# Will this change to a Trainium2 kernel pass its check?

The kernel runs 3 model parts in a row (w2v, aftf, olmo1) on the 8 cores of one Trainium2 chip. It is written with Tile and Bass and kept as a source tree under src/, which a build step joins into one file. The check builds it, runs it in the instruction-level simulator with the race detector on, and compares the outputs with a reference. The source before the change passes.

## The change

~~~diff
--- a/src/aftf/load.py
+++ b/src/aftf/load.py
@@ -14,11 +14,9 @@
 def positions(K):
     return [blocked(K, "pos", "aftf_pos")]
 def early(K):
-    return [
-        *(folded(K, f"w{n}2", "aftf_w_" + n) for n in "kvq"),
-        folded(K, "wup2", "aftf_w_mup"),
-        blocked(K, "wdn2", "aftf_w_mdown"),
-    ]
+    return [folded(K, f"w{n}2", "aftf_w_" + n) for n in "kvq"]
+def mlp(K):
+    return [folded(K, "wup2", "aftf_w_mup"), blocked(K, "wdn2", "aftf_w_mdown")]
 def late(K):
     return [blocked(K, "wo2", "aftf_w_o")]
 
--- a/src/common/mlp.py
+++ b/src/common/mlp.py
@@ -28,7 +28,7 @@
             s.last(s.act, hid, a[p.vec], a.pair[3])
             banks.give(s.act.tick(nc.scalar.activation(out=out, in_=ps, func=ACTF.Gelu_apprx_tanh, bias=b)))
             yield
-def down(K, s, p, banks, tiles):
+def down(K, s, p, banks, tiles, dve=True):
     nc, a, T = K.nc, K.A, p.T
     w, hid = a[p.wdn], a[p.hid]
     s.pe.wait(*banks.emptied[-1:])
@@ -37,18 +37,18 @@
             ps = banks.take(nr * T)
             for k in range(4):
                 mm = nc.tensor.matmul(ps, lhsT=w[:, k, 128 * j : 128 * j + 128], rhs=hid[:, k, r0 * T : r0 * T + nr * T], start=k == 0, stop=k == 3)
-            e, copy = ((s.dve, nc.vector.tensor_copy), (s.act, nc.scalar.copy))[banks.i % 2]
+            e, copy = (s.dve, nc.vector.tensor_copy) if dve and banks.i % 2 == 0 else (s.act, nc.scalar.copy)
             e.wait(s.pe.tick(mm))
             out = a[f"{p.ps}{j // 4}"]
             s.last(s.pe, w, hid)
             s.last(e, out, a.pair[3])
             banks.give(e.tick(copy(out[:, r0 : r0 + nr, T * (j % 4) : T * (j % 4) + T], ps.rearrange("p (s t) -> p s t", t=T))))
             yield
-def run(K, p, ups=(), downs=(), loads=()):
+def run(K, p, ups=(), downs=(), loads=(), dve=True):
     a = K.A
     with section(K, f"mlp_{p.hid}_{len(ups)}{len(downs)}") as s:
         banks = Banks(K, s)
-        for steps in (up(K, s, p, banks, ups), down(K, s, p, banks, downs)):
+        for steps in (up(K, s, p, banks, ups), down(K, s, p, banks, downs, dve)):
             for _ in steps:
                 if banks.i == 1:
                     K.stream.put(K, s, loads, (s.pe, 1))
--- a/src/common/warm.py
+++ b/src/common/warm.py
@@ -1,9 +1,11 @@
 from src.common.section import section
+def matmuls(K, ps, n):
+    ident = K.A["ident"]
+    for _ in range(n):
+        step = K.nc.tensor.matmul(ps, lhsT=ident[:, :], rhs=ident[:, :].unsqueeze(1).broadcast_to([128, 4, 128]), start=True, stop=True)
+    return step
 def run(K, n):
     with section(K, "warm") as s:
-        ident = K.A["ident"]
-        for _ in range(n):
-            step = K.nc.tensor.matmul(K.A.bank(7)[:, 0:128], lhsT=ident[:, :], rhs=ident[:, :], start=True, stop=True)
-        s.pe.tick(step)
-        s.last(s.pe, ident, K.A.pair[3])
+        s.pe.tick(matmuls(K, K.A.bank(7), n))
+        s.last(s.pe, K.A["ident"], K.A.pair[3])
 
--- a/src/schedule.py
+++ b/src/schedule.py
@@ -28,39 +28,38 @@
     load_(K, "first", load.first(K))
     load.entered(K)
     consts.make(K)
+    load_(K, "late_rows", load.late_rows(K))
     K.read_rank()
     load_(K, "kept", load.kept(K) + load.after(K))
     with exchange.round_of(K, 6, "h0_1", "mixA_d", "mixB_d", "hA_d", "pA_d0", "pA_d1"):
         w2v_enter.run(K)
         gather(K, "h0_1", "h0_s")
-        load.late_columns(K)
-        both = attend.Attend(K, (w2v.A, w2v.B))
-        attend.steps(K, both, 12, qkv.Rest(K, load.second(K)))
+        both, dense = attend.Attend(K, (w2v.A, w2v.B)), qkv.Dense(K)
+        attend.steps(K, both, 12, qkv.Rest(K, load.project(K)))
         scatter(K, "mixA_d", "mixA_s")
-        attend.steps(K, both, 5, kept=attend.FLIPS)
-        project.matmuls(K, A, olmo1_load.vectors(K) + olmo1_load.gate_up(K, "up00", "up01"))
+        attend.steps(K, both, 5, dense, kept=attend.FLIPS)
+        project.matmuls(K, A, load.up(K) + olmo1_load.vectors(K) + olmo1_load.gate_up(K, "up00"))
         project.statistics(K, A)
         project.norm(K, A)
         project.columns(K, A)
         gather(K, "hA_d", "hA_s")
         project.bias(K, A)
         olmo1_load.cast(K)
-        attend.steps(K, both, 7)
+        attend.steps(K, both, 7, dense)
         scatter(K, "mixB_d", "mixB_s")
         tables.load(K, ACTF.Gelu_apprx_tanh)
+        mlp.run(K, A, range(4), loads=load.down(K) + olmo1_load.gate_up(K, "up01", "gate00") + aftf_load.positions(K))
         fold = olmo1_fold.Fold(K, 0)
         olmo1_fold.steps(K, fold, 8)
-        mlp.run(K, A, range(4), loads=load.third(K) + olmo1_load.gate_up(K, "gate00", "gate01") + aftf_load.positions(K) + aftf_load.early(K) + aftf_load.vectors(K))
-        mlp.run(K, A, downs=range(4))
+        mlp.run(K, A, downs=range(4), dve=False)
         scatter(K, "pA_d0", "pA_s0")
-        mlp.run(K, A, downs=range(4, 8))
+        mlp.run(K, A, downs=range(4, 8), dve=False)
         pA = scatter(K, "pA_d1", "pA_s1", later=True)
         project.matmuls(K, B)
         project.statistics(K, B)
         pA()
-        aftf_load.cast(K)
     with exchange.round_of(K, 5, "x1_d", "hB_d", "mix2_d", "h2_d0", "h2_d1"):
-        finish.run(K, A, ("stg2", 0), olmo1_load.gate_up(K, "up11"))
+        finish.run(K, A, ("stg2", 0), olmo1_load.gate_up(K, "gate01") + aftf_load.early(K) + aftf_load.vectors(K))
         enter.run(K, a["yA"])
         project.columns(K, aftf_groups.ENTER)
         x1 = gather(K, "x1_d", "x1_s", later=True)
@@ -73,11 +72,12 @@
         near.flip(K)
         olmo1_fold.steps(K, fold, 4)
         warm.run(K, 20)
-        mix.run(K, aftf_load.late(K))
+        aftf_load.cast(K)
+        mix.run(K, aftf_load.late(K) + aftf_load.mlp(K))
         scatter(K, "mix2_d", "mix2_s")
         olmo1_fold.steps(K, fold)
         mlp.run(K, B, (0, 1))
-        project.matmuls(K, P, olmo1_load.gate_up(K, "up10", "gate10"))
+        project.matmuls(K, P, olmo1_load.gate_up(K, "up10", "up11", "gate10"))
         project.statistics(K, P)
         project.norm(K, P)
         mlp.run(K, B, (2,))
--- a/src/w2v/attend.py
+++ b/src/w2v/attend.py
@@ -26,9 +26,11 @@
         if 0 <= i - 4 < n:
             self.copied.append(copy(K, s, self.todo[i - 4], i - 4, *self.flipped[i - 4]))
         if rest:
-            rest.step(s, i)
+            rest.go(s, i, 0)
         if i < n:
             self.exps.append(weigh(K, s, self.todo[i], i, self.exps[-2:-1], [m for m, _ in self.flipped[i - 4 : i - 3]]))
+        if rest:
+            rest.go(s, i, 1)
         if 0 <= i - 3 < n:
             self.flipped.append(flip(K, s, i - 3, FLIPS[(i - 3) % 2], self.scaled[i - 3], self.copied[-2:-1]))
         if 0 <= i - 1 < n:
--- a/src/w2v/enter.py
+++ b/src/w2v/enter.py
@@ -1,42 +1,44 @@
-from src.common import norms, vectors
+from src.common import norms, vectors, warm
 from src.common.section import section
 from src.common.types import ACTF, ALU
 from src.w2v import qkv
 from src.w2v.config import D, EPS
-from src.w2v.load import BA, EARLY_COLUMNS, GA
+from src.w2v.load import BA, EARLY_COLUMNS, GA, LATE_COLUMNS
 ROWS, X = 80, 5
 GROUPS = ((0, 1), (2, 3), (4,))
 def run(K):
     nc, a, st = K.nc, K.A, K.A["st1"]
     with section(K, "enter_w2v") as s:
-        columns = s.pe.tick(vectors.flip(K, a.bank(7)[:, 0:18], a["rows0"], EARLY_COLUMNS))
+        early, late = a.bank(7)[:, 0:18], a.bank(7)[:, 32:53]
+        vectors.flip(K, early, a["rows0"], EARLY_COLUMNS)
+        columns = s.pe.tick(vectors.flip(K, late, a["rows1"], LATE_COLUMNS))
+        warm.matmuls(K, a.bank(6), 9)
         sums = [sums_of(K, s, t) for t in (3, 4)]
         for t in (0, 1):
             ready = norms.stats(s, nc, a[f"xt{t}"], st[:, t, :])
         for t in (0, 1):
             ready = norms.mean_var(s, nc, st[:, t, :], ready)
-        ready = {0: norms.rstd(s, nc, st[:, 0:2, :], EPS, a["power"][:, 0:2], ready)}
-        two = norms.mean_var(s, nc, st[:, 2, :], norms.stats(s, nc, a["xt2"], st[:, 2, :]))
-        norms.moments(s, nc, st[:, 3, :], D, sums[0])
-        ready[1] = norms.rstd(s, nc, st[:, 2:4, :], EPS, a["power"][:, 0:2], (s.dve, s.dve.n))
-        flipped = [flip(K, s, t, normalize(K, s, t, ready[0])) for t in (0, 1)]
+        first = norms.rstd(s, nc, st[:, 0:2, :], EPS, a["power"][:, 0:2], ready)
+        norms.mean_var(s, nc, st[:, 2, :], norms.stats(s, nc, a["xt2"], st[:, 2, :]))
+        flipped = [flip(K, s, t, normalize(K, s, t, first)) for t in (0, 1)]
         s.dve.wait(columns)
-        s.act.wait(s.dve.tick(nc.vector.tensor_copy(a["vec0"][:, :], a.bank(7)[:, 0:18])))
+        nc.vector.tensor_copy(a["vec1"][:, 0:21], late)
+        s.act.wait(s.dve.tick(nc.vector.tensor_copy(a["vec0"][:, :], early)))
         sc = st[0:ROWS, X, :]
         rows = norms.stats(s, nc, a["xe1"], sc)
         rows = norms.rstd(s, nc, sc, EPS, a["power"][0:ROWS, 0:1], norms.mean_var(s, nc, sc, rows))
         done = {0: emptied(K, s, 0, flipped[-1])}
-        ready[2] = norms.rstd(s, nc, st[:, 4:5, :], EPS, a["power"][:, 0:1], norms.moments(s, nc, st[:, 4, :], D, sums[1]))
-        keys, asked = keys_of(K, s, 0, done[0]), queries_of(K, s, 0)
-        taken = biased(K, s, 0, keys)
+        second = norms.rstd(s, nc, st[:, 2:4, :], EPS, a["power"][:, 0:2], norms.moments(s, nc, st[:, 3, :], D, sums[0]))
         s.dve.wait(rows)
         x = s.dve.tick(norms.normalize(nc, a["xe1"][:, :], a["xe1"][:, :], sc))
+        third = norms.rstd(s, nc, st[:, 4:5, :], EPS, a["power"][:, 0:1], norms.moments(s, nc, st[:, 4, :], D, sums[1]))
+        keys = keys_of(K, s, 0, done[0])
         sent = row_columns(K, s, x)
-        flipped = [flip(K, s, t, normalize(K, s, t, ready[1])) for t in (2, 3)]
+        taken, asked = biased(K, s, 0, keys), queries_of(K, s, 0)
+        flipped = [flip(K, s, t, normalize(K, s, t, second)) for t in (2, 3)]
         stored = [values_of(K, s, t, 6, sent[0]) for t in (0, 1)]
-        last = normalize(K, s, 4, ready[2])
+        last, asked = normalize(K, s, 4, third), asking(K, s, 0, asked)
         done[1] = emptied(K, s, 1, flipped[-1])
-        asked = asking(K, s, 0, asked)
         stored = qkv.valued(K, s, s.act, 0, 2, a.bank(6)[:, 0:256], stored[-1])
         flipped = flip(K, s, 4, last, *done[0])
         keys, more = keys_of(K, s, 1, [taken, *done[1]]), queries_of(K, s, 1, asked)
@@ -48,10 +50,11 @@
         biased(K, s, 2, keys)
         asking(K, s, 2, more)
         qkv.valued(K, s, s.dve, 4, 1, a.bank(6)[:, 0:128], values_of(K, s, 4, 6, stored))
-        s.last(s.pe, a["rows0"], a["ones"], a["ident"], a["xe1"], a["h0_0"], *(a[f"w{n}1"] for n in "qkv"), *(a[f"xt{t}"] for t in range(5)))
+        s.last(s.pe, a["rows0"], a["rows1"], a["ones"], a["ident"], a["xe1"], a["h0_0"], *(a[f"w{n}1"] for n in "qkv"), *(a[f"xt{t}"] for t in range(5)))
         s.last(s.pool, st, a["power"])
         for e in (s.act, s.dve):
             s.last(e, a["h0_0"], a["vec0"], st, *a.pair)
+        s.last(s.dve, a["vec1"])
         s.last(s.act, a["sq"], a["xt3"], a["xt4"])
 def sums_of(K, s, t):
     x, junk, sc = K.A[f"xt{t}"], K.A["sq"][:, 2 * (t % 2) : 2 * (t % 2) + 2, :], K.A["st1"][:, t, :]
--- a/src/w2v/load.py
+++ b/src/w2v/load.py
@@ -1,6 +1,5 @@
 from concourse import bass
 from src.common import vectors
-from src.common.section import section
 from src.common.stream import blocked, folded
 from src.w2v.config import A, B, rows
 GA, BA, BQ, BK = 0, 8, 16, 17
@@ -14,17 +13,14 @@
     t = [(xt[t], xt[t][:, :], x[128 * t : 128 * t + 128, :]) for t in range(5)]
     v = {n: vectors.row(K, "rows0", "w2v_" + n, c) for n, c in EARLY.items()}
     w = {n: folded(K, f"w{n}1", "w2v_w_" + n) for n in "kqv"}
-    return [*t[0:2], v["g_a"], v["b_a"], v["b_k"], v["b_q"], *t[2:4], w["k"], w["q"], w["v"], t[4]]
+    return [*t[0:4], v["g_a"], v["b_a"], v["b_k"], v["b_q"], t[4], w["k"], w["q"], w["v"]]
 def entered(K):
     nc, x, xe = K.nc, K.ins["w2v_x"], K.A["xe1"]
     rank = nc.scalar.partition_id()
     nc.scalar.dma_start(out=xe[0:64, :], in_=x[bass.ds(rank * 64 + 640, 64), :])
     nc.scalar.dma_start(out=xe[64:80, :], in_=x[bass.ds(rank * 16 + 1152, 16), :])
-    for n, c in LATE.items():
-        _, dst, src = vectors.row(K, "rows1", "w2v_" + n, c)
-        nc.scalar.dma_start(out=dst, in_=src)
-    _, dst, src = vectors.row(K, "bo1", "w2v_b_o", 0)
-    nc.scalar.dma_start(out=dst, in_=src)
+def late_rows(K):
+    return [vectors.row(K, "rows1", "w2v_" + n, c) for n, c in LATE.items()] + [vectors.row(K, "bo1", "w2v_b_o", 0)]
 def kept(K):
     out = []
     for g in (A, B):
@@ -34,15 +30,10 @@
     return out
 def after(K):
     return [(K.A["bd1"], K.A["bd1"][:, :], K.ins["w2v_b_down"][:].unsqueeze(0).broadcast_to([96, 1024]))]
-def second(K):
-    return [blocked(K, "wo1", "w2v_w_o"), folded(K, "wup1", "w2v_w_up")]
-def third(K):
+def project(K):
+    return [blocked(K, "wo1", "w2v_w_o")]
+def up(K):
+    return [folded(K, "wup1", "w2v_w_up")]
+def down(K):
     return [blocked(K, "wdn1", "w2v_w_down")]
-def late_columns(K):
-    with section(K, "vectors_w2v") as s:
-        ps = K.A.bank(7)[:, 0:21]
-        s.dve.wait(s.pe.tick(vectors.flip(K, ps, K.A["rows1"], LATE_COLUMNS)))
-        s.dve.tick(K.nc.vector.tensor_copy(K.A["vec1"][:, 0:21], ps))
-        s.last(s.pe, K.A["rows1"], K.A["ones"])
-        s.last(s.dve, K.A["vec1"], K.A.pair[3])
 
--- a/src/w2v/qkv.py
+++ b/src/w2v/qkv.py
@@ -1,3 +1,4 @@
+from src.common import warm
 from src.common.types import ACTF, ALU
 from src.w2v.config import BLOCK
 from src.w2v.load import BK, BQ
@@ -27,55 +28,78 @@
 def parity(cols, odd):
     return cols.rearrange("p (i two) -> p i two", two=2)[:, :, odd]
 class Rest:
-    STEPS = {3: "keys", 4: "more", 5: "values", 6: "queries_b0", 7: "more_values", 8: "flip_values", 9: "queries_b1"}
+    CHUNKS = {2: (1, 1), 3: (2, 1), 4: (1, 0), 5: (1, 1), 6: (1, 1), 7: (1, 1), 8: (1, 1), 9: (1, 1), 10: (1, 1)}
     def __init__(self, K, loads):
-        self.K, self.h0, self.h1, self.marks, self.loads = K, K.A["h0_0"], K.A["h0_1"], [], loads
-    def step(self, s, i):
-        s.pe.wait(*self.marks)
-        if i in self.STEPS:
-            self.s = s
-            self.marks.append(getattr(self, self.STEPS[i])(self.K.A.bank(7)))
+        self.K, self.h0, self.h1, self.marks, self.loads, self.ps = K, K.A["h0_0"], K.A["h0_1"], [], loads, K.A.bank(7)
+        self.pieces = self.all()
+    def go(self, s, i, place):
+        self.s = s
+        if not place:
+            s.pe.wait(*self.marks)
+        n = self.CHUNKS.get(i, (0, 0))[place]
+        for _ in range(n):
+            next(self.pieces)
+        if n:
             s.last(s.pe, self.h0, self.h1, *(self.K.A[f"w{n}1"] for n in "qkv"))
-            s.last(self.marks[-1][0], self.K.A.pair[3])
-    def project(self, ps, w, cols):
-        return self.s.pe.tick(features(self.K, ps, w, cols))
-    def keys(self, ps):
-        full = self.project(ps, "wk1", lambda k: self.h1[:, :, 80 * k : 80 * k + 64])
-        self.K.stream.put(self.K, self.s, self.loads, full)
-        return biased(self.K, self.s, BLOCK, 512, ps, full)
-    def more(self, ps):
-        K, s, kT, b = self.K, self.s, self.K.A["kT"], self.K.A["vec0"][:, BK : BK + 1]
-        self.project(ps[:, 0:128], "wk1", lambda k: self.h1[:, :, 80 * k + 64 : 80 * k + 80])
-        full = self.project(ps[:, 128:320], "wq1", lambda k: self.some(k, 1))
-        s.dve.wait(full)
+            s.last(s.act, self.K.A.pair[3])
+            s.last(s.dve, self.K.A.pair[3])
+    def project(self, ps, w, cols, by):
+        self.s.pe.wait(*self.marks)
+        for k in range(8):
+            step = self.K.nc.tensor.matmul(ps, lhsT=self.K.A[w][:, k, :], rhs=cols(k), start=k == 0, stop=k == 7)
+            if k < 7 and k % by == by - 1:
+                yield
+        self.full = self.s.pe.tick(step)
+    def all(self):
+        K, ps, h0, h1, kT, b = self.K, self.ps, self.h0, self.h1, self.K.A["kT"], self.K.A["vec0"][:, BK : BK + 1]
+        first, rest = (lambda k: h1[:, :, 80 * k : 80 * k + 64]), (lambda k: h1[:, :, 80 * k + 64 : 80 * k + 80])
+        yield from self.project(ps, "wk1", first, 2)
+        K.stream.put(K, self.s, self.loads, self.full)
+        self.marks.append(biased(K, self.s, BLOCK, 512, ps, self.full))
+        yield
+        yield from self.project(ps[:, 0:128], "wk1", rest, 8)
+        yield
+        yield from self.project(ps[:, 128:320], "wq1", lambda k: self.some(k, 1), 8)
+        s = self.s
+        s.dve.wait(self.full)
         s.last(s.dve, kT)
         s.dve.tick(K.nc.vector.tensor_scalar(out=kT[:, BLOCK + 512 : BLOCK + 640], in0=ps[:, 0:128], scalar1=b, scalar2=None, op0=ALU.add))
-        return queries(K, s, "A", 320, 192, ps[:, 128:320], full)
+        self.marks.append(queries(K, s, "A", 320, 192, ps[:, 128:320], self.full))
+        yield
+        yield from self.project(ps[:, 0:320], "wq1", lambda k: parity(h0[:, k, :], 0), 3)
+        self.marks.append(queries(K, self.s, "B", 0, 320, ps[:, 0:320], self.full))
+        yield
+        yield from self.project(ps, "wv1", first, 2)
+        self.transposed(ps, 0, 512)
+        yield
+        yield from self.project(ps[:, 0:128], "wv1", rest, 8)
+        self.transposed(ps[:, 0:128], 512, 128)
+        yield
+        s, vT = self.s, K.A["vT"]
+        s.pe.wait(*self.marks)
+        for t in range(5):
+            step = K.nc.tensor.transpose(K.A.half(7)[:, 128 * t : 128 * t + 128], vT[:, 128 * t : 128 * t + 128], K.A["ident"][:, :])
+        s.last(s.pe, vT, K.A["ident"])
+        s.last(s.act, vT)
+        self.marks.append(valued(K, s, s.act, 5, 5, K.A.half(7)[:, 0:640], s.pe.tick(step)))
+        yield
+        yield from self.project(ps[:, 0:192], "wq1", lambda k: self.some(k, 0), 8)
+        yield
+        yield from self.project(ps[:, 192:320], "wq1", lambda k: h1[:, 6:8, 80 * k : 80 * k + 64], 8)
+        yield
+        yield from self.project(ps[:, 320:448], "wq1", rest, 8)
+        self.marks.append(queries(K, self.s, "B", 320, 448, ps[:, 0:448], self.full))
+        yield
     def some(self, k, odd):
         return self.h1[:, 0:6, 80 * k : 80 * k + 64].rearrange("p r (i two) -> p r i two", two=2)[:, :, :, odd]
-    def values(self, ps):
-        return self.transposed(ps, 0, 512, self.project(ps, "wv1", lambda k: self.h1[:, :, 80 * k : 80 * k + 64]))
-    def more_values(self, ps):
-        ps = ps[:, 0:128]
-        self.vT = self.transposed(ps, 512, 128, self.project(ps, "wv1", lambda k: self.h1[:, :, 80 * k + 64 : 80 * k + 80]))
-        return self.vT
-    def transposed(self, ps, c, n, full):
-        self.s.act.wait(full)
-        return self.s.act.tick(self.K.nc.scalar.copy(self.K.A["vT"][:, c : c + n], ps))
-    def flip_values(self, _):
-        K, ps = self.K, self.K.A.half(7)[:, 0:640]
-        self.s.pe.wait(self.vT)
-        for t in range(5):
-            step = K.nc.tensor.transpose(ps[:, 128 * t : 128 * t + 128], K.A["vT"][:, 128 * t : 128 * t + 128], K.A["ident"][:, :])
-        self.s.last(self.s.pe, K.A["vT"], K.A["ident"])
-        self.s.last(self.s.act, K.A["vT"])
-        return valued(K, self.s, self.s.act, 5, 5, ps, self.s.pe.tick(step))
-    def queries_b0(self, ps):
-        full = self.project(ps[:, 0:320], "wq1", lambda k: parity(self.h0[:, k, :], 0))
-        return queries(self.K, self.s, "B", 0, 320, ps[:, 0:320], full)
-    def queries_b1(self, ps):
-        self.project(ps[:, 0:192], "wq1", lambda k: self.some(k, 0))
-        self.project(ps[:, 192:320], "wq1", lambda k: self.h1[:, 6:8, 80 * k : 80 * k + 64])
-        full = self.project(ps[:, 320:448], "wq1", lambda k: self.h1[:, :, 80 * k + 64 : 80 * k + 80])
-        return queries(self.K, self.s, "B", 320, 448, ps[:, 0:448], full)
+    def transposed(self, ps, c, n):
+        self.s.act.wait(self.full)
+        self.marks.append(self.s.act.tick(self.K.nc.scalar.copy(self.K.A["vT"][:, c : c + n], ps)))
+class Dense:
+    def __init__(self, K):
+        self.K = K
+    def go(self, s, i, place):
+        if place:
+            warm.matmuls(self.K, self.K.A.bank(7), 1)
+            s.last(s.pe, self.K.A["ident"], self.K.A.pair[3])
 
~~~

## Review

Nothing has been printed yet besides the change itself. This opens the schedule: which sections run in what order before the change, and where do the moved loads and the dense attention steps land?

~~~text
$ cat -n src/schedule.py | sed -n '1,80p'
1	from src.aftf import enter, mix, near
2	from src.aftf import groups as aftf_groups
3	from src.aftf import load as aftf_load
4	from src.aftf import plan as aftf_plan
5	from src.common import arena, consts, exchange, finish, mlp, project, stores, tables, warm
6	from src.common.context import Kernel
7	from src.common.types import ACTF
8	from src.olmo1 import down, gateup
9	from src.olmo1 import enter as olmo1_enter
10	from src.olmo1 import fold as olmo1_fold
11	from src.olmo1 import load as olmo1_load
12	from src.olmo1 import plan as olmo1_plan
13	from src.w2v import attend, load, qkv
14	from src.w2v import enter as w2v_enter
15	from src.w2v import config as w2v
16	from src.w2v import plan as w2v_plan
17	from src.w2v.groups import GROUP
18	PLAN = {**consts.PLAN, **w2v_plan.PLAN, **aftf_plan.PLAN, **olmo1_plan.PLAN}
19	def run(tc, ins, outs):
20	    nc = tc.nc
21	    with nc.sbuf_tensor("arena", [128, arena.SIZE // 4], arena.F32) as slab:
22	        K = Kernel(tc, ins, outs, arena.Arena(nc, slab, PLAN))
23	        with tc.manual_schedule():
24	            stages(K)
25	def stages(K):
26	    a, load_ = K.A, K.stream.issue
27	    A, B, (C, D), P = GROUP["A"], GROUP["B"], aftf_groups.STRIPES, aftf_groups.PROJECT
28	    load_(K, "first", load.first(K))
29	    load.entered(K)
30	    consts.make(K)
31	    K.read_rank()
32	    load_(K, "kept", load.kept(K) + load.after(K))
33	    with exchange.round_of(K, 6, "h0_1", "mixA_d", "mixB_d", "hA_d", "pA_d0", "pA_d1"):
34	        w2v_enter.run(K)
35	        gather(K, "h0_1", "h0_s")
36	        load.late_columns(K)
37	        both = attend.Attend(K, (w2v.A, w2v.B))
38	        attend.steps(K, both, 12, qkv.Rest(K, load.second(K)))
39	        scatter(K, "mixA_d", "mixA_s")
40	        attend.steps(K, both, 5, kept=attend.FLIPS)
41	        project.matmuls(K, A, olmo1_load.vectors(K) + olmo1_load.gate_up(K, "up00", "up01"))
42	        project.statistics(K, A)
43	        project.norm(K, A)
44	        project.columns(K, A)
45	        gather(K, "hA_d", "hA_s")
46	        project.bias(K, A)
47	        olmo1_load.cast(K)
48	        attend.steps(K, both, 7)
49	        scatter(K, "mixB_d", "mixB_s")
50	        tables.load(K, ACTF.Gelu_apprx_tanh)
51	        fold = olmo1_fold.Fold(K, 0)
52	        olmo1_fold.steps(K, fold, 8)
53	        mlp.run(K, A, range(4), loads=load.third(K) + olmo1_load.gate_up(K, "gate00", "gate01") + aftf_load.positions(K) + aftf_load.early(K) + aftf_load.vectors(K))
54	        mlp.run(K, A, downs=range(4))
55	        scatter(K, "pA_d0", "pA_s0")
56	        mlp.run(K, A, downs=range(4, 8))
57	        pA = scatter(K, "pA_d1", "pA_s1", later=True)
58	        project.matmuls(K, B)
59	        project.statistics(K, B)
60	        pA()
61	        aftf_load.cast(K)
62	    with exchange.round_of(K, 5, "x1_d", "hB_d", "mix2_d", "h2_d0", "h2_d1"):
63	        finish.run(K, A, ("stg2", 0), olmo1_load.gate_up(K, "up11"))
64	        enter.run(K, a["yA"])
65	        project.columns(K, aftf_groups.ENTER)
66	        x1 = gather(K, "x1_d", "x1_s", later=True)
67	        project.norm(K, B)
68	        project.columns(K, B)
69	        x1()
70	        gather(K, "hB_d", "hB_s")
71	        project.bias(K, B)
72	        near.weigh(K)
73	        near.flip(K)
74	        olmo1_fold.steps(K, fold, 4)
75	        warm.run(K, 20)
76	        mix.run(K, aftf_load.late(K))
77	        scatter(K, "mix2_d", "mix2_s")
78	        olmo1_fold.steps(K, fold)
79	        mlp.run(K, B, (0, 1))
80	        project.matmuls(K, P, olmo1_load.gate_up(K, "up10", "gate10"))
~~~

The old order is printed: late_columns at line 36 follows gather h0_1, aftf_load.cast sits at line 61, early weights load at line 53. The change opens these hazards: cast of aftf vectors now after near; bank 7 shared by Dense and project. What does aftf_load.cast write?

~~~text
$ cat -n src/aftf/load.py | sed -n '1,23p'
1	from src.aftf.config import BA, BK, BM, BQ, BUP, BV, GA, GM
2	from src.common.stream import blocked, folded
3	def vectors(K):
4	    i, t, loads = K.ins, K.A["vec2_b"], []
5	    for name, c, n in (("g_a", GA, 8), ("b_a", BA, 8), ("b_q", BQ, 1), ("b_k", BK, 1), ("b_v", BV, 1), ("g_m", GM, 8), ("b_m", BM, 8)):
6	        loads.append((t, t[:, c : c + n], i["aftf_" + name][:].rearrange("(p k) -> p k", k=n)))
7	    loads.append((t, t[:, BUP : BUP + 4], i["aftf_b_mup"][:].rearrange("(j p) -> p j", p=128), "by elements"))
8	    loads.append((K.A["bkrow"], K.A["bkrow"][:, :], i["aftf_b_k"][:].unsqueeze(0)))
9	    for n, src in (("bo2", "b_o"), ("bd2", "b_mdown")):
10	        loads.append((K.A[n], K.A[n][:, :], i["aftf_" + src][:].unsqueeze(0).broadcast_to([64, 1024])))
11	    return loads
12	def cast(K):
13	    K.nc.gpsimd.tensor_copy(K.A["vec2"][:, 0:39], K.A["vec2_b"][:, 0:39])
14	def positions(K):
15	    return [blocked(K, "pos", "aftf_pos")]
16	def early(K):
17	    return [
18	        *(folded(K, f"w{n}2", "aftf_w_" + n) for n in "kvq"),
19	        folded(K, "wup2", "aftf_w_mup"),
20	        blocked(K, "wdn2", "aftf_w_mdown"),
21	    ]
22	def late(K):
23	    return [blocked(K, "wo2", "aftf_w_o")]
~~~

The question is which lines over src/ read or write the aftf and olmo vectors and rows, so that the moved cast and the moved vector loads can be ordered against their readers.

~~~text
$ grep -rnE 'vec2|vec2_b|bkrow|bo2|bd2|nearT|negmax|wk2|wv2|wq2|"w\{|\.vec\b|vec=|vec3' src
src/olmo1/plan.py:25:    "vec3": (197 * KB + 320, (128, 16), F32, 0, 15),
src/olmo1/plan.py:26:    "vec3_b": (197 * KB + 384, (128, 16), BF16, 0, 5),
src/olmo1/fold.py:17:        high, g, t = a[f"{w}{self.c}1"], a["vec3"], a[f"ft{self.c}{self.i % 3}"]
src/olmo1/fold.py:23:        low, g, t = a[f"{w}{self.c}0"], a["vec3"], a[f"ft{self.c}{(self.i - 1) % 3}"]
src/olmo1/load.py:2:    t = K.A["vec3_b"]
src/olmo1/load.py:5:    K.nc.gpsimd.tensor_copy(K.A["vec3"][:, :], K.A["vec3_b"][:, :])
src/common/mlp.py:26:            b, out = a[p.vec][:, p.bup + j : p.bup + j + 1], hid[:, j, r0 * T : r0 * T + nr * T]
src/common/mlp.py:28:            s.last(s.act, hid, a[p.vec], a.pair[3])
src/common/project.py:44:    z, h, vec = a[p.z], a[p.h], a[p.vec]
src/aftf/mix.py:25:        out, near = K.A.bank(bank)[:, 128 * r : 512], K.A["nearT"][:, columns(r)]
src/aftf/mix.py:30:    vec, m = a["vec2"], a["negmax"]
src/aftf/mix.py:33:        k, full = project(K, s, 0, "wk2", a["bkrow"][:, :])
src/aftf/mix.py:39:        v, full = project(K, s, 1, "wv2")
src/aftf/mix.py:46:        q, full = project(K, s, 2, "wq2")
src/aftf/mix.py:57:        s.last(s.pe, a["x1_d"], a["wk2"], a["wv2"], a["wq2"], a["bkrow"], a["ones"], a["ident"], a["nearT"])
src/aftf/groups.py:3:ENTER = SimpleNamespace(T=MINE, at=0, z="zg2", h="x1_s", vec="vec2", gain=GA, bias=BA, banks=(4, 5))
src/aftf/groups.py:4:PROJECT = SimpleNamespace(T=MINE, mix="mix2_d", w="wo2", bias_row=None, halves=(0, 2), xb="xC", x="xC", z="zg2", scratch="stg2", row=1, eps=EPS, after="bd2")
src/aftf/groups.py:7:        T=32, at=32 * h, z="zg2", h=f"h2_s{h}", vec="vec2", gain=GM, bias=BM, banks=((4, 5), (0, 2))[h], hd=f"h2_d{h}", wup="wup2", hid=f"hid2_{h}", bup=BUP,
src/aftf/near.py:8:    pos, m = a["pos"], a["negmax"]
src/aftf/near.py:20:    pos, nearT = a["pos"], a["nearT"]
src/aftf/near.py:29:            emptied.append(s.dve.tick(nc.vector.tensor_copy(nearT[:, columns(r)], ps[:, 128 * r : 512])))
src/aftf/near.py:31:        s.last(s.dve, nearT, a.pair[3])
src/aftf/plan.py:5:    "nearT": (156 * KB + 256, (128, 1280), BF16, 0, 10),
src/aftf/plan.py:6:    "wq2": (22 * KB, (128, 8, 128), BF16, 5, 10),
src/aftf/plan.py:7:    "wk2": (24 * KB, (128, 8, 128), BF16, 5, 10),
src/aftf/plan.py:8:    "wv2": (20 * KB, (128, 8, 128), BF16, 5, 10),
src/aftf/plan.py:30:    "bo2": (199 * KB, (64, 1024), BF16, 5, 8),
src/aftf/plan.py:31:    "bd2": (201 * KB, (64, 1024), BF16, 5, 15),
src/aftf/plan.py:32:    "vec2": (197 * KB + 160, (128, 40), F32, 0, 15),
src/aftf/plan.py:33:    "vec2_b": (198 * KB, (128, 40), BF16, 0, 7),
src/aftf/plan.py:35:    "negmax": (198 * KB + 512, (128, 8), F32, 0, 10),
src/aftf/plan.py:36:    "bkrow": (198 * KB + 128, (1, 128), BF16, 0, 10),
src/aftf/enter.py:12:        s.pool.tick(nc.gpsimd.tensor_tensor(out=a["xC"][:, :], in0=x[:, :], in1=a["bo2"][:, :], op=ALU.add))
src/aftf/enter.py:14:        s.last(s.pool, x, a["xC"], a["bo2"], a["power"])
src/aftf/load.py:4:    i, t, loads = K.ins, K.A["vec2_b"], []
src/aftf/load.py:8:    loads.append((K.A["bkrow"], K.A["bkrow"][:, :], i["aftf_b_k"][:].unsqueeze(0)))
src/aftf/load.py:9:    for n, src in (("bo2", "b_o"), ("bd2", "b_mdown")):
src/aftf/load.py:13:    K.nc.gpsimd.tensor_copy(K.A["vec2"][:, 0:39], K.A["vec2_b"][:, 0:39])
src/aftf/load.py:18:        *(folded(K, f"w{n}2", "aftf_w_" + n) for n in "kvq"),
src/w2v/groups.py:7:        T=g.mine, mix=f"mix{n}_d", w="wo1", bias_row="bo1", halves=((0, 2), (6, 7))["AB".index(n)], xb=f"x{n}b", x="x" + n, z="zg", h=f"h{n}_s", scratch="stg1", row="AB".index(n), vec="vec1", gain=GM, bias=BM, eps=EPS,
(43 lines in all)
~~~

The schedule lines do not show the steps of attention. Which banks and waits does attend.py use, and how does it call rest.step?

~~~text
$ cat -n src/w2v/attend.py | sed -n '1,80p'
1	from src.common.section import section
2	from src.common.types import ACTF, ALU, AX
3	from src.w2v.config import BLOCK
4	from src.w2v.load import BV
5	def units(g, b):
6	    q0, n = g.spans[b]
7	    return [(g, b, e, q0 + 128 * i, 128 * i) for i in range(n // 128) for e in range(2)] + [(g, b, None, q0 + n - 64, n - 64)]
8	def pieces(g, b):
9	    q, end = g.spans[b][0], sum(g.spans[b])
10	    while q < end:
11	        stop = min(end, (q // 256 + 1) * 256)
12	        yield q - g.spans[b][0], q // 256, q % 256 // 32, (stop - q) // 32
13	        q = stop
14	FLIPS = (4, 6)
15	class Attend:
16	    def __init__(self, K, groups):
17	        self.K, self.s, self.i = K, None, 0
18	        self.todo = [u for g in groups for b in range(2) for u in units(g, b)]
19	        self.exps, self.scaled, self.flipped, self.copied, self.mixed = [], [], [], [], []
20	    def into(self, s):
21	        self.s = s
22	    def ends(self, i):
23	        return 0 <= i < len(self.todo) and (i + 1 == len(self.todo) or self.todo[i + 1][:2] != self.todo[i][:2])
24	    def step(self, rest=None):
25	        K, s, i, n = self.K, self.s, self.i, len(self.todo)
26	        if 0 <= i - 4 < n:
27	            self.copied.append(copy(K, s, self.todo[i - 4], i - 4, *self.flipped[i - 4]))
28	        if rest:
29	            rest.step(s, i)
30	        if i < n:
31	            self.exps.append(weigh(K, s, self.todo[i], i, self.exps[-2:-1], [m for m, _ in self.flipped[i - 4 : i - 3]]))
32	        if 0 <= i - 3 < n:
33	            self.flipped.append(flip(K, s, i - 3, FLIPS[(i - 3) % 2], self.scaled[i - 3], self.copied[-2:-1]))
34	        if 0 <= i - 1 < n:
35	            self.scaled.append(scale(K, s, i - 1, self.exps[i - 1]))
36	        if self.ends(i - 4):
37	            self.mixed.append(mix(K, s, *self.todo[i - 4][:2], self.copied[-2:], self.mixed[-1:]))
38	        self.i += 1
39	def weigh(K, s, unit, i, pair_free, p_free):
40	    nc, a = K.nc, K.A
41	    g, b, e, q0, _ = unit
42	    q, kT, pair, p, att = a["q" + g.name], a["kT"], a.pair[i % 2], a[f"p{i % 4}"], a["att1"]
43	    st = att[:, i, :]
44	    s.pe.wait(*pair_free)
45	    for half in range(2):
46	        c = BLOCK * b + 320 * half
47	        for e1 in (0, 1) if e is None else (e,):
48	            rows = slice(64 * e1, 64 * e1 + 64)
49	            out, cols = (pair[rows, half, 0:320], slice(q0, q0 + 64)) if e is None else (pair[:, half, 0:320], slice(q0, q0 + 128))
50	            step = nc.tensor.matmul(out, lhsT=q[rows, cols], rhs=kT[rows, c : c + 320], start=True, stop=True)
51	    s.dve.wait(s.pe.tick(step))
52	    top = s.dve.tick(nc.vector.tensor_reduce(out=st[:, 0:1], in_=pair[:, :, 0:320], axis=AX.XY, op=ALU.max, negate=True))
53	    s.act.wait(top, *p_free)
54	    out = p[:, :].rearrange("p (h c) -> p h c", h=2)
55	    s.last(s.pe, q, kT)
56	    s.last(s.act, pair, att, p)
57	    return s.act.tick(nc.scalar.activation(out=out, in_=pair[:, :, 0:320], func=ACTF.Exp, bias=st[:, 0:1], scale=1.0, accum_out=st[:, 1:2]))
58	def scale(K, s, i, ready):
59	    nc, p, att = K.nc, K.A[f"p{i % 4}"], K.A["att1"]
60	    st = att[:, i, :]
61	    s.dve.wait(ready)
62	    s.dve.wait(s.dve.tick(nc.vector.reciprocal(st[:, 2:3], st[:, 1:2])))
63	    s.last(s.dve, p, att)
64	    return s.dve.tick(nc.vector.tensor_scalar(out=p[:, :], in0=p[:, :], scalar1=st[:, 2:3], scalar2=None, op0=ALU.mult))
65	def flip(K, s, i, bank, ready, bank_free):
66	    nc, p, ps = K.nc, K.A[f"p{i % 4}"], K.A.half(bank)
67	    s.pe.wait(ready, *bank_free)
68	    for r in range(5):
69	        step = nc.tensor.transpose(ps[:, 128 * r : 128 * r + 128], p[:, 128 * r : 128 * r + 128], K.A["ident"][:, :])
70	    s.last(s.pe, p, K.A["ident"], K.A.pair[bank // 2])
71	    return s.pe.tick(step), bank
72	def copy(K, s, unit, i, ready, bank):
73	    nc, a = K.nc, K.A
74	    _, b, e, _, c = unit
75	    cols = a.half(bank)[:, 0:640].rearrange("p (r t) -> p r t", r=5)
76	    clock, put = (s.dve, nc.vector.tensor_copy) if i % 4 == 3 else (s.act, nc.scalar.copy)
77	    clock.wait(ready)
78	    for e1 in (0, 1) if e is None else (e,):
79	        pT, n = a[f"pT{2 * b + e1}"], 64 if e is None else 128
80	        step = put(pT[:, :, c : c + n], cols[:, :, 64 * e1 : 64 * e1 + 64] if e is None else cols)
~~~

The schedule lines do not show the enter section. What is the old order, and where are banks 6 and 7 written and drained in src/w2v/enter.py?

~~~text
$ cat -n src/w2v/enter.py | sed -n '1,80p'
1	from src.common import norms, vectors
2	from src.common.section import section
3	from src.common.types import ACTF, ALU
4	from src.w2v import qkv
5	from src.w2v.config import D, EPS
6	from src.w2v.load import BA, EARLY_COLUMNS, GA
7	ROWS, X = 80, 5
8	GROUPS = ((0, 1), (2, 3), (4,))
9	def run(K):
10	    nc, a, st = K.nc, K.A, K.A["st1"]
11	    with section(K, "enter_w2v") as s:
12	        columns = s.pe.tick(vectors.flip(K, a.bank(7)[:, 0:18], a["rows0"], EARLY_COLUMNS))
13	        sums = [sums_of(K, s, t) for t in (3, 4)]
14	        for t in (0, 1):
15	            ready = norms.stats(s, nc, a[f"xt{t}"], st[:, t, :])
16	        for t in (0, 1):
17	            ready = norms.mean_var(s, nc, st[:, t, :], ready)
18	        ready = {0: norms.rstd(s, nc, st[:, 0:2, :], EPS, a["power"][:, 0:2], ready)}
19	        two = norms.mean_var(s, nc, st[:, 2, :], norms.stats(s, nc, a["xt2"], st[:, 2, :]))
20	        norms.moments(s, nc, st[:, 3, :], D, sums[0])
21	        ready[1] = norms.rstd(s, nc, st[:, 2:4, :], EPS, a["power"][:, 0:2], (s.dve, s.dve.n))
22	        flipped = [flip(K, s, t, normalize(K, s, t, ready[0])) for t in (0, 1)]
23	        s.dve.wait(columns)
24	        s.act.wait(s.dve.tick(nc.vector.tensor_copy(a["vec0"][:, :], a.bank(7)[:, 0:18])))
25	        sc = st[0:ROWS, X, :]
26	        rows = norms.stats(s, nc, a["xe1"], sc)
27	        rows = norms.rstd(s, nc, sc, EPS, a["power"][0:ROWS, 0:1], norms.mean_var(s, nc, sc, rows))
28	        done = {0: emptied(K, s, 0, flipped[-1])}
29	        ready[2] = norms.rstd(s, nc, st[:, 4:5, :], EPS, a["power"][:, 0:1], norms.moments(s, nc, st[:, 4, :], D, sums[1]))
30	        keys, asked = keys_of(K, s, 0, done[0]), queries_of(K, s, 0)
31	        taken = biased(K, s, 0, keys)
32	        s.dve.wait(rows)
33	        x = s.dve.tick(norms.normalize(nc, a["xe1"][:, :], a["xe1"][:, :], sc))
34	        sent = row_columns(K, s, x)
35	        flipped = [flip(K, s, t, normalize(K, s, t, ready[1])) for t in (2, 3)]
36	        stored = [values_of(K, s, t, 6, sent[0]) for t in (0, 1)]
37	        last = normalize(K, s, 4, ready[2])
38	        done[1] = emptied(K, s, 1, flipped[-1])
39	        asked = asking(K, s, 0, asked)
40	        stored = qkv.valued(K, s, s.act, 0, 2, a.bank(6)[:, 0:256], stored[-1])
41	        flipped = flip(K, s, 4, last, *done[0])
42	        keys, more = keys_of(K, s, 1, [taken, *done[1]]), queries_of(K, s, 1, asked)
43	        done[2] = emptied(K, s, 2, flipped)
44	        taken, asked = biased(K, s, 1, keys), asking(K, s, 1, more)
45	        more = [values_of(K, s, t, 7, sent[1]) for t in (2, 3)]
46	        qkv.valued(K, s, s.act, 2, 2, a.bank(7)[:, 0:256], more[-1])
47	        keys, more = keys_of(K, s, 2, [taken, *done[2]]), queries_of(K, s, 2, asked)
48	        biased(K, s, 2, keys)
49	        asking(K, s, 2, more)
50	        qkv.valued(K, s, s.dve, 4, 1, a.bank(6)[:, 0:128], values_of(K, s, 4, 6, stored))
51	        s.last(s.pe, a["rows0"], a["ones"], a["ident"], a["xe1"], a["h0_0"], *(a[f"w{n}1"] for n in "qkv"), *(a[f"xt{t}"] for t in range(5)))
52	        s.last(s.pool, st, a["power"])
53	        for e in (s.act, s.dve):
54	            s.last(e, a["h0_0"], a["vec0"], st, *a.pair)
55	        s.last(s.act, a["sq"], a["xt3"], a["xt4"])
56	def sums_of(K, s, t):
57	    x, junk, sc = K.A[f"xt{t}"], K.A["sq"][:, 2 * (t % 2) : 2 * (t % 2) + 2, :], K.A["st1"][:, t, :]
58	    K.nc.scalar.activation(out=junk[:, 0, :], in_=x[:, :], func=ACTF.Identity, accum_out=sc[:, 2:3])
59	    return s.act.tick(K.nc.scalar.activation(out=junk[:, 1, :], in_=x[:, :], func=ACTF.Square, accum_out=sc[:, 3:4]))
60	def normalize(K, s, t, ready):
61	    x = K.A[f"xt{t}"][:, :]
62	    s.dve.wait(ready)
63	    return s.dve.tick(norms.normalize(K.nc, x, x, K.A["st1"][:, t, :]))
64	def chunk(K, t, k, n=128):
65	    c = 256 * (k % 4) + 128 * (t % 2)
66	    return K.A.half(2 * (t // 2 % 2) + k // 4)[:, c : c + n]
67	def flip(K, s, t, ready, *free):
68	    x = K.A[f"xt{t}"][:, :].rearrange("p (f k) -> p f k", k=8)
69	    s.pe.wait(ready, *free)
70	    for k in range(8):
71	        step = K.nc.tensor.transpose(chunk(K, t, k), x[:, :, k], K.A["ident"][:, :])
72	    return s.pe.tick(step)
73	def emptied(K, s, g, full):
74	    c, n = 256 * g, 128 * len(GROUPS[g])
75	    return [[empty(K, s, clock, K.A["h0_0"][:, k, c : c + n], chunk(K, 2 * g, k, n), k, full) for k in ks][-1] for clock, ks in halves(s)]
76	def halves(s):
77	    return (s.dve, range(4)), (s.act, range(4, 8))
78	def empty(K, s, clock, out, in_, k, full):
79	    nc, vec = K.nc, K.A["vec0"]
80	    g, b = vec[:, GA + k : GA + k + 1], vec[:, BA + k : BA + k + 1]
~~~

ENTER at src/aftf/groups.py line 3 names vec2 with gain GA and bias BA, and schedule line 65 runs project.columns on it. Does project.columns read vec2, on which engine, before the moved cast?

~~~text
$ cat -n src/common/project.py | sed -n '1,61p'
1	from src.common import norms
2	from src.common.section import section
3	from src.common.types import ACTF, ALU
4	def matmuls(K, p, loads=()):
5	    nc, a, T = K.nc, K.A, p.T
6	    mix, w = a[p.mix], a[p.w]
7	    with section(K, "project_" + p.x) as s:
8	        for half, bank in enumerate(p.halves):
9	            ps, cols = a.bank(bank)[0:T, :], slice(512 * half, 512 * half + 512)
10	            if p.bias_row:
11	                nc.tensor.matmul(ps, lhsT=a["ones"][0:1, 0:T], rhs=a[p.bias_row][0:1, cols], start=True, stop=False)
12	                s.last(s.pe, a["ones"], a[p.bias_row])
13	            for r in range(8):
14	                mm = nc.tensor.matmul(ps, lhsT=mix[:, r, :], rhs=w[:, r, cols], start=r == 0 and not p.bias_row, stop=r == 7)
15	                if half == r == 0:
16	                    K.stream.put(K, s, loads, s.pe.tick(mm))
17	            s.free(s.pe.tick(mm), a.pair[bank // 2])
18	        s.last(s.pe, mix, w)
19	def statistics(K, p):
20	    nc, a, T = K.nc, K.A, p.T
21	    x, xb, sc = a[p.x], a[p.xb], a[p.scratch][0:T, p.row, :]
22	    with section(K, "stats_" + p.x) as s:
23	        for half, bank in enumerate(p.halves):
24	            ps, cols = a.bank(bank), slice(512 * half, 512 * half + 512)
25	            s.dve.wait(s.dve.tick(nc.vector.tensor_tensor(out=x[:, cols], in0=xb[:, cols], in1=ps[0:T, :], op=ALU.add)))
26	            s.last(s.dve, a.pair[bank // 2])
27	            ready = s.dve.tick(nc.vector.bn_stats(out=sc[:, 2 + 6 * half : 8 + 6 * half], in_=x[:, cols]))
28	        norms.rstd(s, nc, sc, p.eps, a["power"][0:T, 0:1], norms.mean_var(s, nc, sc, ready))
29	        s.last(s.dve, x, xb)
30	        s.last(s.pool, a["power"], a[p.scratch])
31	def norm(K, p):
32	    nc, a, T = K.nc, K.A, p.T
33	    x, z, sc = a[p.x], a[p.z], a[p.scratch][0:T, p.row, :]
34	    with section(K, "norm_" + p.x) as s:
35	        s.dve.tick(norms.normalize(nc, z[0:T, :], x[:, :], sc))
36	        s.last(s.dve, x, z, a[p.scratch])
37	def bias(K, p):
38	    x, after = K.A[p.x], K.A[p.after]
39	    with section(K, "bias_" + p.x) as s:
40	        s.pool.tick(K.nc.gpsimd.tensor_tensor(out=x[:, :], in0=x[:, :], in1=after[0 : p.T, :], op=ALU.add))
41	        s.last(s.pool, x, after)
42	def columns(K, p):
43	    nc, a, T = K.nc, K.A, p.T
44	    z, h, vec = a[p.z], a[p.h], a[p.vec]
45	    with section(K, "columns_" + p.h) as s:
46	        for half, clock in enumerate((s.dve, s.act)):
47	            ps, chunks = a.half(p.banks[half]), (range(5), range(5, 8))[half]
48	            for i, k in enumerate(chunks):
49	                x = z[p.at : p.at + T, :].rearrange("p (f k) -> p f k", k=8)[:, :, k]
50	                step = nc.tensor.transpose(ps[:, T * i : T * i + T], x, a["ident"][p.at : p.at + T, p.at : p.at + T])
51	            clock.wait(s.pe.tick(step))
52	            for i, k in enumerate(chunks):
53	                g, b = vec[:, p.gain + k : p.gain + k + 1], vec[:, p.bias + k : p.bias + k + 1]
54	                out, in_ = h[:, k, :], ps[:, T * i : T * i + T]
55	                if half:
56	                    step = nc.scalar.activation(out=out, in_=in_, func=ACTF.Identity, bias=b, scale=g)
57	                else:
58	                    step = nc.vector.tensor_scalar(out=out, in0=in_, scalar1=g, scalar2=b, op0=ALU.mult, op1=ALU.add)
59	            clock.tick(step)
60	            s.last(clock, h, vec, a.pair[p.banks[half] // 2])
61	        s.last(s.pe, z, a["ident"])
~~~

The enter section up to line 80 is printed. Which banks do keys_of, queries_of, values_of and row_columns write, and what orders the warm matmuls on bank 6 and the two flips on bank 7 with them?

~~~text
$ cat -n src/w2v/enter.py | sed -n '80,116p'
80	    g, b = vec[:, GA + k : GA + k + 1], vec[:, BA + k : BA + k + 1]
81	    clock.wait(full)
82	    if clock is s.act:
83	        return s.act.tick(nc.scalar.activation(out=out, in_=in_, func=ACTF.Identity, bias=b, scale=g))
84	    return s.dve.tick(nc.vector.tensor_scalar(out=out, in0=in_, scalar1=g, scalar2=b, op0=ALU.mult, op1=ALU.add))
85	def row_columns(K, s, ready):
86	    nc, a = K.nc, K.A
87	    x, marks = a["xe1"][:, :].rearrange("p (f k) -> p f k", k=8), []
88	    s.pe.wait(ready)
89	    for half, (clock, ks) in enumerate(halves(s)):
90	        ps = a.half(6 + half)
91	        for k in ks:
92	            step = nc.tensor.transpose(ps[:, ROWS * (k % 4) : ROWS * (k % 4) + ROWS], x[:, :, k], a["ident"][0:ROWS, 0:ROWS])
93	        full = s.pe.tick(step)
94	        for k in ks:
95	            mark = empty(K, s, clock, a["h0_s"][:, k, :], ps[:, ROWS * (k % 4) : ROWS * (k % 4) + ROWS], k, full)
96	        s.free(mark, a["h0_s"])
97	        marks.append(mark)
98	    return marks
99	def keys_of(K, s, g, ready):
100	    c, n = 256 * g, 128 * len(GROUPS[g])
101	    s.pe.wait(*ready)
102	    return s.pe.tick(qkv.features(K, K.A.bank(4)[:, 0:n], "wk1", lambda k: K.A["h0_0"][:, k, c : c + n]))
103	def biased(K, s, g, full):
104	    n = 128 * len(GROUPS[g])
105	    return qkv.biased(K, s, 256 * g, n, K.A.bank(4)[:, 0:n], full)
106	def queries_of(K, s, g, *free):
107	    c, n = 256 * g, 128 * len(GROUPS[g])
108	    s.pe.wait(*free)
109	    return s.pe.tick(qkv.features(K, K.A.bank(5)[:, 0 : n // 2], "wq1", lambda k: qkv.parity(K.A["h0_0"][:, k, c : c + n], 1)))
110	def asking(K, s, g, full):
111	    n = 64 * len(GROUPS[g])
112	    return qkv.queries(K, s, "A", 128 * g, n, K.A.bank(5)[:, 0:n], full)
113	def values_of(K, s, t, bank, *free):
114	    s.pe.wait(*free)
115	    ps = K.A.bank(bank)[:, 128 * (t % 2) : 128 * (t % 2) + 128]
116	    return s.pe.tick(qkv.values(K, ps, lambda k: K.A["h0_0"][:, k, 128 * t : 128 * t + 128]))
~~~

The lib question is how the build treats a section that reads a tensor no earlier instruction wrote: where do the libraries speak of uninitialized or unwritten reads?

~~~text
$ grep -rnE '[Uu]ninit|unwritten|never written|not written|before.*(it is|being) written' lib/concourse
(library or docs, not printed)
~~~

project.py lines 52 to 60 read vec2 as gain and bias on DVE and scalar, before the new cast; lib points at an uninitialized-read check in bass_interp_rust.pyi line 462. Next, which banks do mix and steps in attend.py use beside the Dense matmuls on bank 7?

~~~text
$ cat -n src/w2v/attend.py | sed -n '80,103p'
80	        step = put(pT[:, :, c : c + n], cols[:, :, 64 * e1 : 64 * e1 + 64] if e is None else cols)
81	        s.last(clock, pT, a.pair[bank // 2])
82	    return clock.tick(step)
83	def mix(K, s, g, b, ready, bank_free):
84	    nc, a, n = K.nc, K.A, g.spans[b][1]
85	    out, mixed = a.bank(5)[:, 0:n], a[f"mix{g.name}_s"]
86	    s.pe.wait(*ready, *bank_free)
87	    for r in range(5):
88	        for e in range(2):
89	            rows, pT = slice(64 * e, 64 * e + 64), a[f"pT{2 * b + e}"]
90	            step = nc.tensor.matmul(out[rows, :], lhsT=a["v"][:, 5 * b + r, rows], rhs=pT[:, r, 0:n], start=r == 0, stop=r == 4)
91	            s.last(s.pe, pT, a["v"])
92	    s.dve.wait(s.pe.tick(step))
93	    for c, h, s0, ns in pieces(g, b):
94	        dst, src = mixed[:, s0 : s0 + ns, 32 * h : 32 * h + 32], out[:, c : c + 32 * ns].rearrange("p (s i) -> p s i", i=32)
95	        step = nc.vector.tensor_scalar(out=dst, in0=src, scalar1=a["vec1"][:, BV : BV + 1], scalar2=None, op0=ALU.add)
96	    s.last(s.dve, mixed, a["vec1"], a.pair[2])
97	    return s.dve.tick(step)
98	def steps(K, attend, n, rest=None, kept=FLIPS[:1]):
99	    with section(K, f"attend{attend.i}") as s:
100	        attend.into(s)
101	        for _ in range(n):
102	            attend.step(rest)
103	    assert len(attend.copied) == len(attend.flipped) or attend.flipped[-1][1] in kept, "the transposes of a paused unit would be lost"
~~~

The attend lines asked for do not show the constants. Does consts.py write vec2 or bytes beside it, and is ident or ones written before the enter section?

~~~text
$ cat -n src/common/consts.py | sed -n '1,17p'
1	from src.common.types import ALU, BF16, F32
2	KB = 1024
3	PLAN = {
4	    "ident": (203 * KB, (128, 128), BF16, 0, 17),
5	    "power": (203 * KB + 256, (128, 8), F32, 0, 17),
6	    "warm": (203 * KB + 288, (128, 8), F32, 0, 17),
7	    "ones": (204 * KB, (1, 512), BF16, 0, 17),
8	    "ident_f": (64 * KB + 512, (128, 128), F32, 0, 0),
9	}
10	def make(K):
11	    K.nc.gpsimd.memset(K.A["power"][:, :], -0.5)
12	    K.nc.scalar.copy(K.A["warm"][:, :], K.A["power"][:, :])
13	    nc, f, b = K.nc, K.A["ident_f"], K.A["ident"]
14	    nc.gpsimd.memset(f[:, :], 0.0)
15	    nc.gpsimd.affine_select(out=f[:, :], in_=f[:, :], pattern=[[-1, 128]], compare_op=ALU.not_equal, fill=1.0, base=0, channel_multiplier=1)
16	    nc.gpsimd.tensor_copy(b[:, :], f[:, :])
17	    nc.gpsimd.memset(K.A["ones"][:, :], 1.0)
~~~

The grep pointed to bass_interp_rust.pyi line 462 on unwritten bytes. What exactly does the simulator do on a read of unwritten SBUF bytes, or of bytes another tensor wrote?

~~~text
$ cat -n lib/concourse/bass_interp_rust.pyi | sed -n '448,475p'
(library or docs, not printed)
~~~

A build refusal could come first: does the Python source of Tile raise where a section reads a tensor that no earlier instruction wrote?

~~~text
$ grep -rnE '(read|used) before|no writer|without a (write|writer)|reads? .*(never|nothing).*(wr|wrote)' lib/concourse
(library or docs, not printed)
~~~

The printed lines show vec2 with one writer, src/aftf/load.py line 13, no memset of it in src/common/consts.py, and columns_x1_s reading it before the moved cast. What does the check report for the read of vec2 in columns_x1_s?

## Verdict

1. The change moves aftf_load.cast from schedule line 61 to after warm.run, just before mix.run.
2. Before, the gpsimd copy at src/aftf/load.py line 13 filled vec2 ahead of project.columns(ENTER) at schedule line 65.
3. Now ENTER (src/aftf/groups.py line 3: vec2, gain GA, bias BA) reads vec2 at src/common/project.py lines 53 to 58 on DVE and scalar first. The grep over src/ printed no other writer, and consts.py does not touch vec2. The later cast likely just waits for the readers. By lib/concourse/bass_interp_rust.pyi, while check_uninitialized_reads is on (its default), a read of unwritten bytes raises. This weighs most, and likely fires.
4. Bank 7 under Dense: mix uses bank 5 and flips use half 4 or 6, so no overlap appears; Rest ends first, its chunks summing to 2+3+1+12 = 18, its pieces to 4+1+1+3+4+1+1+1+1+1 = 18.
5. Enter: both row flips stay apart in bank 7 (columns 0:18 and 32:53), and row_columns waits for a DVE mark after both copies. Bank 6 warm matmuls precede row_columns on the tensor engine.
6. Still open, weighed low: Banks in mlp.py with dve=False, the internals of finish.py and Tile's handling of the load ring were not read.

Forecast: bad read.

## The check

~~~text
tile_stack_w2v_aftf_olmo1.py: 39 modules, 1398 lines
E   concourse.bass_interp.WorkerFailure: Worker process crashed during simulation: 1 (exit code 1), 3 (exit code 1), 4 (exit code 1), 5 (exit code 1), 6 (exit code 1), 7 (exit code 1), 8 (exit code 1)
E   Worker 1 raised RuntimeError: Attempt to read data for sbuf tensor timed_kernel/vec2_199 (id: 112) accessed memory that's uninitialized [len(self.mem_ids) = 153]
E   caused by RuntimeError: in instruction I-1653: OpDebugInfo(OpDebugInfoData { op_name: None, tensorizer_id: None, filename: Some("tile_stack_w2v_aftf_olmo1.py"), lineno: Some(622), bass_funcname: Some("common_project__columns"), kernel_name: Some("test_tile_stack_w2v_aftf_olmo1:timed_kernel/columns_x1_s"), 
E   (The other workers' errors are in this exception's `raised`, and on stderr.)
1 failed
~~~

## Finding the cause

The check names vec2 read in columns_x1_s while uninitialized, on worker 1. To place the cast: what are the exact lines of src/schedule.py around finish, enter and columns in the changed source?

~~~text
$ cat -n src/schedule.py | sed -n '56,82p'
56	        mlp.run(K, A, downs=range(4, 8), dve=False)
57	        pA = scatter(K, "pA_d1", "pA_s1", later=True)
58	        project.matmuls(K, B)
59	        project.statistics(K, B)
60	        pA()
61	    with exchange.round_of(K, 5, "x1_d", "hB_d", "mix2_d", "h2_d0", "h2_d1"):
62	        finish.run(K, A, ("stg2", 0), olmo1_load.gate_up(K, "gate01") + aftf_load.early(K) + aftf_load.vectors(K))
63	        enter.run(K, a["yA"])
64	        project.columns(K, aftf_groups.ENTER)
65	        x1 = gather(K, "x1_d", "x1_s", later=True)
66	        project.norm(K, B)
67	        project.columns(K, B)
68	        x1()
69	        gather(K, "hB_d", "hB_s")
70	        project.bias(K, B)
71	        near.weigh(K)
72	        near.flip(K)
73	        olmo1_fold.steps(K, fold, 4)
74	        warm.run(K, 20)
75	        aftf_load.cast(K)
76	        mix.run(K, aftf_load.late(K) + aftf_load.mlp(K))
77	        scatter(K, "mix2_d", "mix2_s")
78	        olmo1_fold.steps(K, fold)
79	        mlp.run(K, B, (0, 1))
80	        project.matmuls(K, P, olmo1_load.gate_up(K, "up10", "up11", "gate10"))
81	        project.statistics(K, P)
82	        project.norm(K, P)
~~~

The schedule lines requested do not show where finish puts its loads. At which point of finish.run are the aftf vectors put, so that a cast after it finds vec2_b written?

~~~text
$ cat -n src/common/finish.py | sed -n '1,30p'
1	from src.common.section import section
2	from src.common.types import ALU
3	def run(K, p, stats=None, loads=()):
4	    nc, a, T, ident = K.nc, K.A, p.T, K.A["ident"]
5	    x, y, rows = a[p.x], a[p.y], slice(p.at, p.at + T)
6	    parts = [a[f"{p.pd}{h}"] for h in range(2)]
7	    with section(K, f"finish_{p.y}{p.at}") as s:
8	        summed = []
9	        for h, (e, copy) in enumerate(((s.dve, nc.vector.tensor_copy), (s.act, nc.scalar.copy))):
10	            ps = a.bank(h)[:, 0 : 4 * T]
11	            for r in range(8):
12	                mm = nc.tensor.matmul(ps, lhsT=ident[:, :], rhs=parts[h][:, r, :], start=r == 0, stop=r == 7)
13	            full = s.pe.tick(mm)
14	            K.stream.put(K, s, () if h else loads, full)
15	            e.wait(full)
16	            summed.append(e.tick(copy(parts[h][:, 0, :], ps)))
17	            s.last(e, parts[h], a.pair[0])
18	        for h in range(2):
19	            ps, cols = a.half(2 + h)[rows, 0:512], slice(512 * h, 512 * h + 512)
20	            s.pe.wait(summed[h])
21	            for j in range(4):
22	                mm = nc.tensor.transpose(ps[:, 128 * j : 128 * j + 128], parts[h][:, 0, T * j : T * j + T], ident[:, :])
23	            s.dve.wait(s.pe.tick(mm))
24	            done = s.dve.tick(nc.vector.tensor_tensor(out=y[rows, cols], in0=x[rows, cols], in1=ps, op=ALU.add))
25	            if stats:
26	                s.dve.wait(done)
27	                s.dve.tick(nc.vector.bn_stats(out=a[stats[0]][rows, stats[1], 2 + 6 * h : 8 + 6 * h], in_=y[rows, cols]))
28	                s.last(s.dve, a[stats[0]])
29	        s.last(s.pe, *parts, ident)
30	        s.last(s.dve, x, y, a.pair[1])
~~~

The finish lines requested do not show the gpsimd work of the next section. What does enter.run put on the gpsimd engine between finish and the columns of ENTER?

~~~text
$ cat -n src/aftf/enter.py | sed -n '1,14p'
1	from src.aftf.config import EPS
2	from src.common import norms
3	from src.common.section import section
4	from src.common.types import ALU
5	def run(K, x):
6	    nc, a = K.nc, K.A
7	    sc = a["stg2"][0:64, 0, :]
8	    with section(K, "enter_aftf") as s:
9	        ready = norms.mean_var(s, nc, sc)
10	        s.dve.wait(norms.rstd(s, nc, sc, EPS, a["power"][0:64, 0:1], ready))
11	        s.dve.tick(norms.normalize(nc, a["zg2"][:, :], x[:, :], sc))
12	        s.pool.tick(nc.gpsimd.tensor_tensor(out=a["xC"][:, :], in0=x[:, :], in1=a["bo2"][:, :], op=ALU.add))
13	        s.last(s.dve, x, a["zg2"], a["stg2"])
14	        s.last(s.pool, x, a["xC"], a["bo2"], a["power"])
~~~

finish.py line 14 puts the aftf vectors inside its section. Does the kernel pass with the cast after enter.run?

The message names vec2 as uninitialized in columns_x1_s, the section of project.columns(K, aftf_groups.ENTER) at schedule line 64. ENTER takes its gain and bias from vec2, columns 0 to 15, in src/common/project.py lines 53 to 58. The writer of vec2 is the gpsimd copy in aftf_load.cast. The change moved that call from the end of the previous round to schedule line 75, behind warm.run; the vectors are now loaded in finish.run at line 62. So the columns read came earlier in program order than the cast. The cast has to stand after finish.run, which puts the load of vec2_b, and before line 64.

~~~diff
--- a/src/schedule.py
+++ b/src/schedule.py
@@ -61,6 +61,7 @@
     with exchange.round_of(K, 5, "x1_d", "hB_d", "mix2_d", "h2_d0", "h2_d1"):
         finish.run(K, A, ("stg2", 0), olmo1_load.gate_up(K, "gate01") + aftf_load.early(K) + aftf_load.vectors(K))
         enter.run(K, a["yA"])
+        aftf_load.cast(K)
         project.columns(K, aftf_groups.ENTER)
         x1 = gather(K, "x1_d", "x1_s", later=True)
         project.norm(K, B)
@@ -72,7 +73,6 @@
         near.flip(K)
         olmo1_fold.steps(K, fold, 4)
         warm.run(K, 20)
-        aftf_load.cast(K)
         mix.run(K, aftf_load.late(K) + aftf_load.mlp(K))
         scatter(K, "mix2_d", "mix2_s")
         olmo1_fold.steps(K, fold)
~~~

The columns of ENTER likely wait for the cast and the cast for the late load of vec2_b, so the read finds written bytes. The check likely passes; the remaining doubt is a fault later in the run that the first crash hid, such as the moved weight loads.

~~~text
tile_stack_w2v_aftf_olmo1.py: 39 modules, 1398 lines
Relative error of output 0 in the simulator: 3.680e-03
Relative error of output 1 in the simulator: 4.888e-03
Relative error of output 2 in the simulator: 5.939e-03
1 passed
~~~

The fix was run again with one part left out at a time (lines of the changed kernel):
- src/schedule.py:64: needed; without it: E   concourse.bass_interp.WorkerFailure: Worker process crashed during simulation: 2 (exit code 1), 3 (exit code 1), 4 (exit code 1), 5 (exit code 1), 6 (exit code 1), 7 (exit code 1), 8 (exit code 1)
- src/schedule.py:75: not needed, the check passes without it.

What is left of the fix, which passes:

~~~diff
--- a/src/schedule.py
+++ b/src/schedule.py
@@ -61,6 +61,7 @@
     with exchange.round_of(K, 5, "x1_d", "hB_d", "mix2_d", "h2_d0", "h2_d1"):
         finish.run(K, A, ("stg2", 0), olmo1_load.gate_up(K, "gate01") + aftf_load.early(K) + aftf_load.vectors(K))
         enter.run(K, a["yA"])
+        aftf_load.cast(K)
         project.columns(K, aftf_groups.ENTER)
         x1 = gather(K, "x1_d", "x1_s", later=True)
         project.norm(K, B)
~~~

## Why

The change loads vec2_b in finish.run and moves aftf_load.cast, the gpsimd copy from vec2_b to vec2, behind warm.run in src/schedule.py. project.columns(K, aftf_groups.ENTER) comes earlier there and takes gain and bias from vec2 (src/common/project.py lines 53 to 58). The check stopped in columns_x1_s, worker 1 reporting vec2 as uninitialized. With the cast between enter.run and those columns, the check passed, with or without the second cast before mix.run. With that insertion left out and the later cast still deleted, so with no cast at all, workers crashed again. In the source before the change and in the version that passed, a cast of the loaded vec2_b into vec2 preceded the ENTER columns in program order; in the version that failed, the only cast followed them.

Read before the verdict: src/schedule.py:1-80, src/aftf/load.py:1-23, src/w2v/attend.py:1-80, src/w2v/enter.py:1-80, src/common/project.py:1-61, src/w2v/enter.py:80-116, src/w2v/attend.py:80-103, src/common/consts.py:1-17, lib/concourse/bass_interp_rust.pyi:448-475.
